# Will this change to a Trainium2 kernel pass its check?

The kernel runs 3 model parts in a row (retnet, hunyuan, clip) on the 8 cores of one Trainium2 chip. It is written with Tile and Bass and kept as a source tree under src/, which a build step joins into one file. The check builds it, runs it in the instruction-level simulator with the race detector on, and compares the outputs with a reference. The source before the change passes.

## The change

~~~diff
--- a/src/hunyuan/layer.py
+++ b/src/hunyuan/layer.py
@@ -57,6 +57,12 @@
     part = L.keep("part_" + name, [P, every.shape[2]])
     mod_matvec(L, pieces, cols, part[:])
     block.share(every[:], part[:], name)
+    if name == "mod345":
+        sem = block.slots[name]
+        print("SLOT", sem, type(sem), [n for n in dir(sem) if not n.startswith("_")][:20])
+        with L.tc.tile_critical(name="probe", done={}):
+            for v in range(2, 16, 2):
+                L.nc.gpsimd.wait_ge(sem.sem if hasattr(sem, "sem") else sem, v)
 def modulate_first(L, n):
     if n == 0:
         L.first_mod = Matvec(L, L.wm01, [slice(t, D, KT) for t in range(KT)])
~~~

## Review

The diff adds a probe after block.share in src/hunyuan/layer.py for the name mod345: a print, then gpsimd waits on block.slots[name] for 2 to 14. What surrounds the hunk?

~~~text
$ cat -n src/hunyuan/layer.py | sed -n '1,75p'
1	from functools import partial
2	from src.common.exchange import open_block
3	from src.common.handover import Handover
4	from src.common.names import ACTF, ALU, BF, P
5	from src.common.order import run
6	from src.common.planner import Cost
7	from src.common.tiles import spread
8	from src.hunyuan.attention import early_max, exp_scores, last_max, max_row, maxima, send_mix, weigh_values
9	from src.hunyuan.config import D, HT, KT, NT, ORDER_CROSS, ORDER_HEADS, ORDER_OUTPUT, ORDER_QKV, OWN, SL
10	from src.hunyuan.cross import (
11	    centre, co_part, cq_group, cq_norm, cross_scores, cross_turn, cross_values, deviation, squares, turn_mix2,
12	)
13	from src.hunyuan.ffn import (
14	    DOWN_COLS, down_empty, down_finish, down_matmul, down_sum, own_gate, prepare_up, residual_rows, split_gate, split_shift,
15	    up_first, up_second,
16	)
17	from src.hunyuan.loads import (
18	    EARLY, bias_rows, head_rows, plan_cond, plan_down, plan_late_vectors, plan_o, plan_square, plan_text, plan_up, plan_wmod,
19	    plan_wqkv, square,
20	)
21	from src.hunyuan.mod import (
22	    Matvec, mod_finish, mod_matvec, silu_cond, spread_qkv_bias, turn_early_vectors, turn_head_vectors, turn_vectors,
23	)
24	from src.hunyuan.output import o_group, residual_base, share_own_rows, turn_mix
25	from src.hunyuan.plan import (
26	    attention_tiles, constants, cross_tiles, exchanged_tiles, ffn_tiles, head_tiles, norm_tiles, own_tiles, qkv_tiles,
27	    residual_tiles,
28	)
29	from src.hunyuan.qkv import ln_apply, ln_moments, ln_rstd, qk_turn, qkv_matmul, qkv_norm, turn_tiles
30	from src.hunyuan.text import text_gain, text_kv, text_norm, text_share, text_tiles, text_turn
31	COLS = [slice(128 * j, 128 * j + 128) for j in range(33)]
32	def begin(L, _):
33	    constants(L)
34	    norm_tiles(L)
35	def small_loads(L, _):
36	    L.stream.load(plan_cond(L) + bias_rows(L) + head_rows(L))
37	def qkv_weights(L):
38	    L.stream.load(plan_wqkv(L))
39	def first_square(L, _):
40	    L.wo = square(L, {"w_o_first": EARLY, "w_o_mid": 1, "w_o_late": 3})
41	    L.stream.load(plan_o(L, slice(0, EARLY), cut=4), depth=3)
42	def store_early(L, tt):
43	    L.stream.hold([L.before.landed[tt + 1]])
44	    L.before.store(tt)
45	def second_weights(L, _):
46	    L.wm2, plan_m2 = plan_wmod(L, "w_mod2", 22 * 128, 11 * 128)
47	    L.stream.load(plan_m2)
48	def begin_norm(L, _):
49	    qkv_tiles(L)
50	    L.nc.scalar.preload_act_table_set("natural_log_exp_and_others")
51	def first_weights(L, _):
52	    L.wm01, plan_m01 = plan_wmod(L, "w_mod01", 0, 22 * 128, pieces=2)
53	    L.stream.load(plan_m01)
54	def read_index(L):
55	    L.m.index(L.nc.vector)
56	def modulate(L, pieces, cols, block, every, name):
57	    part = L.keep("part_" + name, [P, every.shape[2]])
58	    mod_matvec(L, pieces, cols, part[:])
59	    block.share(every[:], part[:], name)
60	def modulate_first(L, n):
61	    if n == 0:
62	        L.first_mod = Matvec(L, L.wm01, [slice(t, D, KT) for t in range(KT)])
63	    L.first_mod.part(n)
64	    if n + 1 == L.first_mod.parts:
65	        part = L.keep("part_mod01", [P, L.m01.shape[2]])
66	        L.first_mod.total(part[:])
67	        L.before.block.share(L.m01[:], part[:], "mod01")
68	def finish_first(L, _):
69	    L.mod01 = L.keep("mod01", [P, 22])
70	    mod_finish(L, L.m01[:], L.mod01[:], L.b01[:])
71	def finish_mod(L, every, a, b):
72	    mod_finish(L, every, L.modT[:, a * KT:b * KT], L.vec["b_mod"][:, a * KT:b * KT])
73	def output_bias(L):
74	    L.nc.vector.tensor_tensor(L.x1T[:], L.x1T[:], spread(L.vec["b_co"], OWN), ALU.add)
75	def loads_go_on(L):
~~~

Lines 56 to 59 show modulate ends with block.share(every[:], part[:], name), and the probe follows it; lines 2 and 65 to 67 show open_block from src/common/exchange.py and mod01 outside modulate. What are the other places in src/ that name mod345, a block's slots, share or tile_critical?

~~~text
$ grep -rnE 'mod345|m345|\bslots\b|\.share\(|def share|tile_critical|open_block|partial\(modulate|modulate\(' src
src/retnet/stats.py:21:    with L.tc.tile_critical(name=f"hold{n}", done={}):
src/retnet/layer.py:1:from src.common.exchange import open_block
src/retnet/layer.py:31:    block = open_block(L, [L.xall], "x")
src/retnet/layer.py:33:    block.share(L.xall[:], L.xown[:], "x")
src/retnet/layer.py:42:    L.mix_block = open_block(L, [*L.mr.values(), *L.x1r.values()], names)
src/retnet/layer.py:50:    L.ffn_block = open_block(L, [*(L.x1r[b] for b in later), *L.recv.values()], names)
src/retnet/ffn.py:24:    (L.mix_block if b in EARLY else L.ffn_block).share(L.x1r[b][:], L.x1s[b][:], f"x1_{b}")
src/retnet/retention.py:41:def share_mix(L, b):
src/retnet/retention.py:42:    L.mix_block.share(L.mr[b][:], L.mixT[b][:], f"mix{b}")
src/hunyuan/output.py:7:def share_own_rows(L):
src/hunyuan/layer.py:2:from src.common.exchange import open_block
src/hunyuan/layer.py:56:def modulate(L, pieces, cols, block, every, name):
src/hunyuan/layer.py:59:    block.share(every[:], part[:], name)
src/hunyuan/layer.py:67:        L.before.block.share(L.m01[:], part[:], "mod01")
src/hunyuan/layer.py:80:    finish_mod(L, L.m345[:], 1, 4)
src/hunyuan/layer.py:85:    L.cross_block = open_block(L, [*L.cAll, L.rall, L.x2tok], "first0 first1 second rstd x2tok")
src/hunyuan/layer.py:93:    "modo": lambda L: modulate(L, L.wm2, COLS[0:KT], L.heads_block, L.m2, "mod2"), "qk": qk_turn, "max": early_max,
src/hunyuan/layer.py:101:    "modx": lambda L: modulate(L, L.wm345, COLS[0:KT], L.heads_block, L.m345, "mod345"), "land": land, "modf": ffn_modulation,
src/hunyuan/layer.py:108:    L.heads_block = open_block(
src/hunyuan/layer.py:109:        L, [L.m2, L.m345, L.xown, L.Kall, L.Vall, *L.mixg], "mod2 mod345 xown keys values mix0 mix1 sent_keys sent_values")
src/hunyuan/layer.py:121:    L.wm345, plan_m345 = plan_wmod(L, "w_mod345", 33 * 128, 33 * 128, pieces=3)
src/hunyuan/layer.py:122:    L.stream.prefetch("cross", [plan_o(L, slice(EARLY, None)), plan_cq, plan_co[:3], L.gate, plan_m345, plan_co[3:]])
src/hunyuan/layer.py:134:        block.share(L.cAll[0][:, :, k0:k1, :], L.cT[:, 0, k0:k1, :], f"first{i}")
src/hunyuan/layer.py:139:    block.share(L.rall[:], L.rstd[:], "rstd")
src/hunyuan/layer.py:140:    block.share(L.cAll[1][:], L.cT[:, 1, :, :], "second")
src/hunyuan/text.py:36:    L.heads_block.share(L.Kall[0:E], L.kc[0:E], "keys", sent="sent_keys")
src/hunyuan/text.py:37:    L.heads_block.share(L.Vall[:], L.vc[:], "values", sent="sent_values")
src/hunyuan/plan.py:18:    L.m01, L.m2, L.m345 = (L.keep(f"mall{n}", [P, 8, n]) for n in (22, 11, 33))
src/common/handover.py:1:from src.common.exchange import open_block
src/common/handover.py:16:        self.block = open_block(self.L, [*also, *self.landed], [*names, "sent"])
src/common/handover.py:19:        self.block.share(self.landed[b][:], src, name, sent="sent")
src/common/stream.py:32:        with self.m.nc.named_scope("load_" + name), self.m.tc.tile_critical(name=name, done=done):
src/common/memory.py:53:113632  16896  hunyuan.w_mod345      hunyuan.attention hunyuan.query
src/common/exchange.py:3:from src.common.tiles import rows, slots
src/common/exchange.py:16:def open_block(L, landing, names, **how):
src/common/exchange.py:21:        self.slots = dict(zip(names, list(cc.sems)[-len(names):]))
src/common/exchange.py:22:    def share(self, dst, src, name, **how):
src/common/exchange.py:23:        self.send(slots(dst), rows(src), name, repeat="R p f -> S p R f", **how)
src/common/exchange.py:25:        slot, local = self.slots[name], self.slots.get(sent)
src/common/exchange.py:32:            self.slots[sent], n * inc, acquire_for_writing=[t[:] for t in sources], block_collective=True)
(47 lines in all)
~~~

The grep showed that layer.py:101 is the call with the name mod345, on L.heads_block, opened at layer.py:108-109, and that src/common/exchange.py:21 fills slots from cc.sems. What objects are in slots, and who raises the one for mod345 when the block is used at lines 16 to 32?

~~~text
$ cat -n src/common/exchange.py | sed -n '1,40p'
1	from contextlib import ExitStack
2	from src.common.names import CHIP
3	from src.common.tiles import rows, slots
4	RING, STREAMS = 36, 4
5	class Exchange:
6	    def __init__(self, m):
7	        self.m, self.scope, self.opened = m, ExitStack(), 0
8	        m.stack.push(self.scope)
9	    def open(self, landing, names, **how):
10	        self.scope.close()
11	        how = dict(stream=f"turn{self.opened % STREAMS}" if self.opened else "first") | how
12	        cc = self.scope.enter_context(self.m.tc.collective(
13	            replica_groups=CHIP, sems=len(names) if self.opened else RING, shared_outs=[t[:] for t in landing], **how))
14	        self.opened += 1
15	        return Block(self.m, cc, names)
16	def open_block(L, landing, names, **how):
17	    return L.m.exchange.open(landing, names.split() if isinstance(names, str) else names, **how)
18	class Block:
19	    def __init__(self, m, cc, names):
20	        self.m, self.cc = m, cc
21	        self.slots = dict(zip(names, list(cc.sems)[-len(names):]))
22	    def share(self, dst, src, name, **how):
23	        self.send(slots(dst), rows(src), name, repeat="R p f -> S p R f", **how)
24	    def send(self, dst, src, name, sent=None, alone=False, **how):
25	        slot, local = self.slots[name], self.slots.get(sent)
26	        inc = self.cc.remote_dma_broadcast_einops(dst, src, remote_sem=slot, local_sem=local, **how)
27	        self.cc.wait_inc(slot, inc, acquire=[dst], block_collective=alone)
28	        self.trigger = self.cc.last_trigger
29	    def all_sent(self, sent, n, sources):
30	        inc = self.m.nc.gpsimd.remote_dma_broadcast_local_sem_inc
31	        self.cc.wait_inc(
32	            self.slots[sent], n * inc, acquire_for_writing=[t[:] for t in sources], block_collective=True)
~~~

Who reads L.m345?

~~~text
$ cat -n src/hunyuan/layer.py | sed -n '75,150p'
75	def loads_go_on(L):
76	    L.heads_block.all_sent("sent_keys", 1, [L.kc])
77	    L.stream.open_gate(L.gate, L.kc, L.nc.gpsimd)
78	    L.heads_block.all_sent("sent_values", 1, [L.vc])
79	def ffn_modulation(L):
80	    finish_mod(L, L.m345[:], 1, 4)
81	    split_gate(L)
82	    split_shift(L)
83	def land(L):
84	    own_tiles(L)
85	    L.cross_block = open_block(L, [*L.cAll, L.rall, L.x2tok], "first0 first1 second rstd x2tok")
86	STEPS = {
87	    "w": first_weights, "small": small_loads, "wo": second_weights, "sq": first_square, "store": store_early, "begin": begin, "heads": lambda L, _: head_tiles(L), "tables": begin_norm, "cond": lambda L, _: silu_cond(L),
88	    "early": lambda L, _: turn_early_vectors(L), "bias": lambda L, _: spread_qkv_bias(L),
89	    "gains": lambda L, _: turn_head_vectors(L),
90	    "mod": modulate_first,
91	    "finish": finish_first, "mo": ln_moments, "rs": ln_rstd, "apply": ln_apply,
92	    "turn": turn_tiles, "qkv": qkv_matmul, "norm": qkv_norm, "own": share_own_rows, "index": read_index,
93	    "modo": lambda L: modulate(L, L.wm2, COLS[0:KT], L.heads_block, L.m2, "mod2"), "qk": qk_turn, "max": early_max,
94	    "E": exp_scores, "V": weigh_values, "M": maxima, "S": last_max, "R": max_row, "X": send_mix,
95	    "warm": lambda L, n: L.warm(n), "text": text_turn,
96	    "kv": text_kv, "kn": text_norm, "vecs": turn_vectors, "gateo": lambda L: finish_mod(L, L.m2[:], 0, 1),
97	    "base": residual_base, "mix": turn_mix, "gain": text_gain, "share": text_share,
98	    "open": loads_go_on, "o": o_group,
99	    "cq": cq_group, "bco": output_bias, "cn": cq_norm, "cs": cross_scores, "ct": cross_turn, "late": lambda L: L.stream.later("w_up", plan_up(L), L.Vall),
100	    "cv": cross_values, "tx": turn_mix2, "co": co_part,
101	    "modx": lambda L: modulate(L, L.wm345, COLS[0:KT], L.heads_block, L.m345, "mod345"), "land": land, "modf": ffn_modulation,
102	}
103	def take_rows(L, handover, y):
104	    L.y, L.before = y, handover
105	def project(L):
106	    attention_tiles(L)
107	    exchanged_tiles(L)
108	    L.heads_block = open_block(
109	        L, [L.m2, L.m345, L.xown, L.Kall, L.Vall, *L.mixg], "mod2 mod345 xown keys values mix0 mix1 sent_keys sent_values")
110	    L.stream.hold([L.before.landed[NT - 1]])
111	    for tt in range(2, NT):
112	        L.before.store(tt)
113	    L.stream.prefetch("text", [plan_text(L), plan_late_vectors(L)])
114	    text_tiles(L)
115	    run(L, ORDER_QKV, STEPS)
116	def attention(L):
117	    run(L, ORDER_HEADS, STEPS)
118	    L.gate = L.stream.gate("keys_sent")
119	    L.wcq, L.wco = square(L, {"w_cq": 4, "w_cq_late": 2}), square(L, {"w_co": 6})
120	    plan_cq, plan_co = plan_square(L, L.wcq, "w_cq", cut=2), plan_square(L, L.wco, "w_co")
121	    L.wm345, plan_m345 = plan_wmod(L, "w_mod345", 33 * 128, 33 * 128, pieces=3)
122	    L.stream.prefetch("cross", [plan_o(L, slice(EARLY, None)), plan_cq, plan_co[:3], L.gate, plan_m345, plan_co[3:]])
123	def output(L):
124	    residual_tiles(L)
125	    run(L, ORDER_OUTPUT, STEPS)
126	def cross(L):
127	    L.x2T = L.xpT
128	    cross_tiles(L)
129	    run(L, ORDER_CROSS, STEPS)
130	def second_norm(L):
131	    block = L.cross_block
132	    centre(L)
133	    for i, (k0, k1) in enumerate(((0, 3), (3, KT))):
134	        block.share(L.cAll[0][:, :, k0:k1, :], L.cT[:, 0, k0:k1, :], f"first{i}")
135	    squares(L)
136	    prepare_up(L)
137	    own_gate(L)
138	    deviation(L)
139	    block.share(L.rall[:], L.rstd[:], "rstd")
140	    block.share(L.cAll[1][:], L.cT[:, 1, :, :], "second")
141	    L.stream.later("w_down", plan_down(L), L.rall)
142	    L.nc.scalar.preload_act_table(ACTF.Gelu_apprx_tanh)
143	    ffn_tiles(L)
144	    L.m.index(L.nc.tensor)
145	    L.warm(1)
146	def up(L):
147	    up_first(L, lambda: residual_rows(L))
148	    L.recv = [L.take("recv", "recv", [P, 8, SL], BF) for _ in range(NT)]
149	    for ht in range(HT):
150	        up_second(L, ht)
~~~

Exchange.py lines 12-21 showed slots holds items of cc.sems, and line 27 calls cc.wait_inc on the slot; the printed lines of layer.py show finish_mod at line 80 as the reader of L.m345. What does lib/ make cc.sems of, and how does it define wait_inc?

~~~text
$ grep -rnE 'def collective|\bsems\b|def wait_inc|def wait_ge|def tile_critical|class .*Sem(aphore)?[A-Za-z]*' lib/concourse
(library or docs, not printed)
~~~

The output was cut at 40 lines and did not show the collective's definition; it named lib/concourse/tile_rust.pyi:695 (collective wait slots), :849 (tile_critical) and bass.py:1747-1759 (monotonic semaphores, handed out by key). Which lines of the library define the object with wait_inc and hand out its sems?

~~~text
$ grep -rnE 'def wait_inc|def remote_dma_broadcast_einops|self\.sems\b|cc\.sems|class .*Collective|class .*Monotonic|class SemaphoreHandle|def _monotonic_semaphore_at|def wait_ge|def wait_op' lib/concourse
(library or docs, not printed)
~~~

The lines showed that items of tcc.sems carry a .sem (subchip_allgather.py:192) and that a TileCollectiveContext base exists (quad_alltoall.py:736), yet not its definition. Which lines define it, its semaphore objects, wait_inc and the monotonic semaphores?

~~~text
$ grep -rnE '^\s*class (TileCollective\w*|Collective\w*|Monotonic\w*|\w*Semaphore\w*)|def wait_inc|def monotonic|def wait_ge|def _monotonic_semaphore_at|def sems' lib/concourse
(library or docs, not printed)
~~~

The grep pointed to lib/concourse/tile.py:603 for TileCollectiveContext and :727 for wait_inc, and bass_core_rust.pyi:919 for MonotonicSemaphore. What type do the context's sems have?

~~~text
$ cat -n lib/concourse/tile.py | sed -n '700,778p'
(library or docs, not printed)
~~~

The grep pointed to lib/concourse/bass_primitives_rust.pyi:48 for the collective semaphore handle and :206 for wait_ge. What object does the probe pass to wait_ge?

~~~text
$ cat -n lib/concourse/bass_primitives_rust.pyi | sed -n '36,80p'
(library or docs, not printed)
~~~

The stub showed .sem is a plain SemaphoreHandle, so the type likely fits wait_ge (its own signature was not read); the probe itself calls no wait_inc. The hazards are waits for 2 to 14 met by different cores' increments, the probe ahead of the sends on Pool, and a stale ring count. What do docs/ state on each?

~~~text
$ grep -rnE 'tile_critical|[Ss]emaphore race|SemaphoreRace|partial count|rebase|REBASE|remote_sem' docs
(library or docs, not printed)
~~~

The grep pointed to 02-tile.md:118-171 for critical sections, which Tile leaves without waits between their instructions; no docs line on a semaphore race was printed. With done={} and no wait outside Pool, is the section held behind earlier Pool instructions such as the send, and may it wait on another owner's semaphore?

~~~text
$ cat -n docs/trainium-docs/programming-models/02-tile.md | sed -n '116,180p'
(library or docs, not printed)
~~~

Item 10 of the kernel's duties in 02-tile.md asks that the section get a manual dependency of the NoSync kind on every ordinary instruction ahead of it that its body's waits rely on, and names a barrier that can replace it within stated limits; the printed lines did not show traced order on Pool to be kept, nor permit an unlisted foreign semaphore. The diff adds no dependency. Does src/ set any order that would hold the probe behind the send's trigger?

~~~text
$ grep -rnE 'add_manual_dep|issue_after|no_sync_barrier|manual_schedule|priority|TileContext|in_order|wait_ge|barrier\(' src
src/main.py:16:        stack.enter_context(tc.manual_schedule())
src/retnet/stats.py:22:        L.nc.gpsimd.wait_ge(sem, count)
src/retnet/start.py:43:            L.nc.scalar.wait_ge(sem[name], 16)
src/retnet/start.py:46:        L.nc.scalar.wait_ge(sem["own"], 32)
src/retnet/start.py:51:            self.L.nc.scalar.wait_ge(self.sem["sq"], self.count)
src/retnet/start.py:135:        self.empty(lambda n: dve, before=lambda n: n == at["own", NB - 1] and dve.wait_ge(self.sem["sq"], squares),
src/retnet/start.py:136:                   after=lambda n: n in (at["ga"], at["own"]) and dve.wait_ge(self.emptied, n))
src/common/stream.py:37:                    self.queues["bulk"].wait_ge(group, 1)
src/common/stream.py:42:                        queue.wait_ge(sems[load.behind], 16 * len(loads[load.behind]))
src/common/relay.py:11:            self.L.nc.tensor.wait_ge(sem, count)
src/common/relay.py:26:            engine_of(n).wait_ge(self.filled, n + 1)
src/common/order.py:23:    m.tc.add_manual_dep(later.ins, earlier.ins.name, DATA, reason=reason)
~~~

src/main.py:16 enters tc.manual_schedule(), and the grep found one add_manual_dep, at src/common/order.py:23; no line printed shows that it ties the probe to the send. Traced order thus likely keeps the send ahead of the probe on Pool. The meaning of manual_schedule and the detector's rule stayed unread. Is the stepped wait reported as a semaphore race?

## Verdict

1. The change adds Pool waits for 2, 4, up to 14 on the slot of mod345 after block.share (layer.py:59; call at layer.py:101).
2. Before, exchange.py:26-27 sent the rows to that slot and declared one wait_inc for the whole inc. Readers such as finish_mod (layer.py:80) are ordered by that; it still stands, so data are not at risk.
3. Type: the stub gives a collective slot a .sem that is a SemaphoreHandle. The signature of wait_ge was not read, so refusal stays weakly open; 02-tile.md also asks that a body's semaphores come from tc.alloc_semaphore.
4. Deadlock: the probe waits for what an ordinary send raises, and the diff adds neither the NoSync dependency of item 10 in 02-tile.md nor a barrier in its place. main.py:16 turns on manual_schedule, which likely keeps the traced order, send first. Each core then sends before it waits. A deadlock stays open and is weighed as less likely.
5. Stale count: exchange.py:13 and :21 hand out ring slots; whether an earlier count remains was not read. This stays open.
6. Weighs most: the broadcasts of eight cores raise one slot, and nothing orders their arrivals against each other. A threshold below the total can likely be met by one core's increments or another's. The old declaration asked for the full count, the probe asks for partial ones. The amount per core was not read, but steps of 2 below a full count likely are partial. The detector likely reports a semaphore race.

Forecast: semaphore race.

## The check

~~~text
tile_stack_retnet_hunyuan_clip_b.py: 50 modules, 3143 lines
E   concourse.bass_interp.WorkerRaceCondition: Worker process crashed during simulation: 2 (exit code 1), 6 (exit code 1)
E   Worker 2 raised bass_rust.SemaphoreRace: Pool (I-3991) waits for semaphore $168 collective_27_88 >= 2, which can be met by core 1 (I-3982) (incremented it to 2) and also by core 2 (I-3982) (incremented it to 10): on hardware the wait may pass after either.
E   (The other workers' errors are in this exception's `raised`, and on stderr.)
1 failed
~~~

## Finding the cause

The check answered yes: Pool I-3991 waits for collective_27_88 >= 2, which core 1's I-3982 (to 2) and core 2's (to 10) can both meet. The full count is not shown. Which library lines set what remote_dma_broadcast_einops returns and the increment per sender?

~~~text
$ grep -rnE 'remote_dma_broadcast_(einops_)?(local_sem_)?inc|remote_dma_broadcast_local_sem_inc|def remote_dma_broadcast\w*|BROADCAST_\w*INC|_inc_per\w*' lib/concourse/bass.py
(library or docs, not printed)
~~~

Which further races, counts or waits on semaphore collective_27_88 does check.log print?

~~~text
$ grep -rnE 'SLOT|collective_27_88|SemaphoreRace|I-3991|I-3982' check.log
38:bass_rust.SemaphoreRace: Pool (I-3991) waits for semaphore $168 collective_27_88 >= 2, which can be met by core 1 (I-3982) (incremented it to 2) and also by core 2 (I-3982) (incremented it to 10): on hardware the wait may pass after either.
52:bass_rust.SemaphoreRace: Pool (I-3991) waits for semaphore $168 collective_27_88 >= 2, which can be met by core 5 (I-3982) (incremented it to 2) and also by core 2 (I-3982) (incremented it to 10): on hardware the wait may pass after either.
67:E   Worker 2 raised bass_rust.SemaphoreRace: Pool (I-3991) waits for semaphore $168 collective_27_88 >= 2, which can be met by core 1 (I-3982) (incremented it to 2) and also by core 2 (I-3982) (incremented it to 10): on hardware the wait may pass after either.
~~~

check.log lines 38 and 52 show a race of the same wait at 2, once with cores 1 and 2 and once with cores 5 and 2; the grep before it pointed to lib/concourse/bass.py:811 without a count. What does the sender's method there say of the increment?

~~~text
$ cat -n lib/concourse/bass.py | sed -n '808,870p'
(library or docs, not printed)
~~~

layer.py:59 calls share, which passes the pattern R p f -> S p R f at exchange.py:23. What do the stubs say of the increment that the broadcast gives?

~~~text
$ grep -rnE 'broadcast\w*inc|remote_sem_inc|-> int: ?\.\.\..*inc' lib/concourse
(library or docs, not printed)
~~~

bass.py:811 gave no count; the last grep pointed to lib/concourse/tile.py:1009, where a send returns its trigger's remote_sem_inc(). Is that trigger the last_trigger kept in exchange.py:28?

~~~text
$ cat -n lib/concourse/tile.py | sed -n '960,1012p'
(library or docs, not printed)
~~~

The same grep pointed to lib/concourse/tile.py:647 and :677. What do the lines around them say of the slot's starting count?

~~~text
$ cat -n lib/concourse/tile.py | sed -n '604,682p'
(library or docs, not printed)
~~~

tile.py:989-1009 showed that last_trigger is the trigger of the send and that its remote_sem_inc() is the increment that the send returns, the number that exchange.py:27 passes to wait_inc. The slot's starting count was not shown; the race text has one core raise it to 2. Does a single wait for that full count pass the detector and the comparison?

The message names Pool I-3991 waiting for semaphore 168, collective_27_88, at 2. That is the first step of range(2, 16, 2) in the probe after layer.py:59. All cores' broadcasts (I-3982, from block.share, exchange.py:26) raise that one slot on each receiver, and nothing orders them against each other: one core takes it to 2, and core 2 takes it to 10, so the wait at 2 can be met by either. tile.py:1009 gives the increment to wait for as the trigger's remote_sem_inc(), and exchange.py:27 declares just that. The added line wait_ge(..., v) set it off, since it asks for a part of the count that several cores raise. A wait for the full count needs each sender's increments, so their order does not matter.

~~~diff
--- a/src/hunyuan/layer.py
+++ b/src/hunyuan/layer.py
@@ -61,8 +61,7 @@
         sem = block.slots[name]
         print("SLOT", sem, type(sem), [n for n in dir(sem) if not n.startswith("_")][:20])
         with L.tc.tile_critical(name="probe", done={}):
-            for v in range(2, 16, 2):
-                L.nc.gpsimd.wait_ge(sem.sem if hasattr(sem, "sem") else sem, v)
+            L.nc.gpsimd.wait_ge(sem.sem if hasattr(sem, "sem") else sem, block.trigger.ins.remote_sem_inc())
 def modulate_first(L, n):
     if n == 0:
         L.first_mod = Matvec(L, L.wm01, [slice(t, D, KT) for t in range(KT)])
~~~

The kernel likely builds, the semaphore race on collective_27_88 likely disappears, and the outputs likely match the reference, as the probe changes no data. The Pool wait for the full count may lengthen the run. What could still fail is a starting count other than 0 on that slot.

~~~text
tile_stack_retnet_hunyuan_clip_b.py: 50 modules, 3142 lines
Relative error of output 0 in the simulator: 4.580e-03
Relative error of output 1 in the simulator: 5.369e-03
Relative error of output 2 in the simulator: 6.714e-03
1 passed
~~~

## Why

The change adds, behind block.share in modulate (src/hunyuan/layer.py), Pool waits on the slot of mod345 for 2, 4 and so on up to 14. Several cores raise that slot. In the failing run SemaphoreRace was raised for the wait on collective_27_88 >= 2: core 1 (I-3982) took it to 2, core 2 (I-3982) to 10, and either could meet it. No message shows how the later values would fare. With one wait for block.trigger.ins.remote_sem_inc() in place of the loop, the check passed. In these runs a Pool wait for 2, a part of the count that several cores raise, failed, while the whole increment of the send held, as declared by wait_inc in src/common/exchange.py and as waited for in the repaired probe.

Read before the verdict: src/hunyuan/layer.py:1-75, src/common/exchange.py:1-40, src/hunyuan/layer.py:75-150, lib/concourse/tile.py:700-778, lib/concourse/bass_primitives_rust.pyi:36-80, docs/trainium-docs/programming-models/02-tile.md:116-180.
